# Will this change to a Trainium2 kernel pass its check?

The kernel runs 3 model parts in a row (tinyllama, hgrn, minicpm2) on the 8 cores of one Trainium2 chip. It is written with Tile and Bass and kept as a source tree under src/, which a build step joins into one file. The check builds it, runs it in the instruction-level simulator with the race detector on, and compares the outputs with a reference. The source before the change passes.

## The change

~~~diff
--- a/src/common/glu.py
+++ b/src/common/glu.py
@@ -10,12 +10,12 @@
     read = cx.dve.tick(nc.vector.tensor_tensor(tu, up, _spread(row[lo : lo + rows], blocks), ALU.mult))
     cx.hold(nc.vector, s, read)
     return read, cx.dve.tick(nc.vector.tensor_tensor(out, sg, tu, ALU.mult))
-def glu_rows(cx, out, gate, up, scale, scratch, *after):
+def glu_rows(cx, out, gate, up, gate_scale, up_scale, scratch, *after):
     nc = cx.nc
     cx.hold(nc.scalar, *after)
-    s = cx.act.tick(nc.scalar.activation(scratch, gate, ACT.Silu, scale=scale))
+    s = cx.act.tick(nc.scalar.activation(scratch, gate, ACT.Silu, scale=gate_scale))
     cx.hold(nc.vector, s, *after)
-    return s, cx.dve.tick(nc.vector.scalar_tensor_tensor(out, up, scale, scratch, ALU.mult, ALU.mult))
+    return s, cx.dve.tick(nc.vector.scalar_tensor_tensor(out, up, up_scale, scratch, ALU.mult, ALU.mult))
 def _spread(row, blocks):
     return row.unsqueeze(1).to_broadcast([row.shape[0], blocks, row.shape[1]])
 
--- a/src/minicpm2/config.py
+++ b/src/minicpm2/config.py
@@ -5,5 +5,6 @@
 ROWS = N * GROUPS
 QKV = (GROUPS + 2) * E
 FF, FF_BLOCKS, FF_ROWS = 480, 4, 120
+TILE, PART = 32, 240
 SCORE_SCALE, RESIDUAL_SCALE = 0.125, 0.194
 
--- a/src/minicpm2/ffn.py
+++ b/src/minicpm2/ffn.py
@@ -3,7 +3,7 @@
 from src.common.pipes import chain, turn
 from src.common.rows import join_halves
 from src.common.types import ACT, ALU
-from src.minicpm2.config import D, FF, FF_BLOCKS, FF_ROWS, N, OWN, RESIDUAL_SCALE
+from src.minicpm2.config import D, FF_BLOCKS, FF_ROWS, N, OWN, PART, RESIDUAL_SCALE, TILE
 from src.minicpm2.project import operand
 def ffn_in(cx, s):
     nc, p = cx.nc, s.p
@@ -11,21 +11,41 @@
     x = p.xall[1]
     joined = join_halves(cx, x[:], N, N, s.x1all)
     r = gathered_root(cx, p.cols[0:N, 0:3], x[:], 8, D, N, s.x1all)
-    banks = []
-    for h in range(2):
-        bank, free = cx.arena.wide.take()
-        m = cx.pe.tick(chain(cx, bank.f[0:N, 0:FF], [(t, w[:, k, FF * h : FF * h + FF]) for k, t in enumerate(operand(x))], {0: [*free, here, s.x1all], 8: [joined]}))
-        banks.append(bank)
+    bank, free = cx.arena.wide.take()
+    part = lambda g: bank.f[TILE * g : TILE * g + N, 0:PART]
+    cx.hold(nc.tensor, *free, here, s.x1all)
+    for k, tile in enumerate(operand(x)):
+        cx.hold(nc.tensor, *([joined] if k == 8 else ()))
+        for g in range(4):
+            inst = nc.tensor.matmul(part(g), tile, w[:, k, PART * g : PART * g + PART], start=k == 0, stop=k == 11, skip_group_check=True)
+        if k == 7:
+            scale = _spread(cx, s, r)
+    m = cx.pe.tick(inst)
     cx.stream.free("wgu3", m)
-    g, u = (b.f[0:N, 0:FF] for b in banks)
-    read, end = glu_rows(cx, p.hid[:], g, u, p.cols[0:N, 2:3], p.silu[:], m, r)
-    for b in banks:
-        cx.arena.wide.give(b, read, end)
-    bank, m = turn(cx, [(lambda h, j=j: h[0:FF_ROWS, N * j : N * j + N], p.hid[:, j:FF:FF_BLOCKS]) for j in range(FF_BLOCKS)], end)
+    for a in range(2):
+        low, high = (slice(TILE * g, TILE * g + N) for g in (a, 2 + a))
+        read, end = glu_rows(cx, p.hid[:, PART * a : PART * a + PART], part(a), part(2 + a), p.scale[low], p.scale[high], p.silu[high], m, scale)
+    cx.arena.wide.give(bank, read, end)
+    blocks = [(lambda h, b=b: h[0:FF_ROWS, N * b : N * b + N], p.hid[:, PART * (b // 2) + b % 2 : PART * (b // 2) + PART : 2]) for b in range(FF_BLOCKS)]
+    bank, m = turn(cx, blocks, end)
     cx.hold(nc.scalar, m)
     end = cx.act.tick(nc.scalar.activation(p.hT[:], bank.h[0:FF_ROWS, 0 : FF_BLOCKS * N], ACT.Copy))
     cx.arena.small.give(bank, end)
     s.hall = cx.exchange.gather("hid3", p.hall[:], p.hT[:], end)
+def shape_spread(cx, s):
+    nc, p = cx.nc, s.p
+    cx.hold(nc.vector, s.hidden_free)
+    out = p.spread[:].rearrange("k (g n) -> k g n", g=4)
+    s.spread = cx.dve.tick(nc.vector.tensor_copy(out, cx.consts.eye32[0:N, 0:TILE].unsqueeze(1).to_broadcast([N, 4, TILE])))
+def _spread(cx, s, r):
+    nc, p = cx.nc, s.p
+    bank, free = cx.arena.small.take()
+    cx.hold(nc.tensor, *free, r, s.spread)
+    m = cx.pe.tick(nc.tensor.matmul(bank.f[:, 0:1], p.spread[:], p.cols[0:N, 2:3], start=True, stop=True))
+    cx.hold(nc.scalar, m)
+    end = cx.act.tick(nc.scalar.activation(p.scale[:], bank.f[:, 0:1], ACT.Copy))
+    cx.arena.small.give(bank, end)
+    return end
 def ffn_out(cx, s):
     nc, p = cx.nc, s.p
     w, here = cx.stream.get("wd3")
--- a/src/minicpm2/plan.py
+++ b/src/minicpm2/plan.py
@@ -1,6 +1,6 @@
 from types import SimpleNamespace
 from src.common.types import F32
-from src.minicpm2.config import FF, GROUPS, N, OWN, PAIRS, ROWS
+from src.minicpm2.config import GROUPS, N, OWN, PAIRS, PART, ROWS
 def plan(cx, before):
     tile, arena = cx.arena.tile, cx.arena
     p = SimpleNamespace(junk=before.junk, y1=before.y1)
@@ -28,7 +28,7 @@
     p.p = tile("work", "prob3", [ROWS, 641])
     p.new = tile("work", "new3", [ROWS, N])
     p.pT = tile("work", "pT3", [128, 6, ROWS])
-    p.silu = tile("work", "silu3", [N, FF], F32)
-    p.hid = tile("work", "hid3", [N, FF])
+    p.silu, p.hid = tile("work", "silu3", [128, PART], F32), tile("work", "hid3", [N, 2 * PART])
+    p.scale, p.spread = tile("work", "scale3", [128, 1], F32), tile("work", "spread3", [N, 128], F32)
     return p
 
--- a/src/minicpm2/weights.py
+++ b/src/minicpm2/weights.py
@@ -2,14 +2,14 @@
 from src.common.rows import cut, paired, plain
 from src.common.stream import Load
 from src.common.types import ALU
-from src.minicpm2.config import BLOCKS, E, FF, FF_BLOCKS, FF_ROWS, GROUPS, N, OWN, QKV
+from src.minicpm2.config import BLOCKS, E, FF, FF_ROWS, GROUPS, N, OWN, QKV
 def loads(ins, until):
     cache = lambda n: [(lambda t: t[:], ins[n].rearrange("b o (p j) e -> p (b o) (j e)", j=BLOCKS))]
     qkv = []
     for n, lo, w in (("w_q", 0, OWN), ("w_k", OWN, E), ("w_v", OWN + E, E)):
         qkv += paired(ins[n], lo, w, OWN)
     small = lambda name, shape, pieces, step: Load(name, shape, cut(pieces, step))
-    down = [(lambda t: t[:].rearrange("p (c j) n -> p c (j n)", j=FF_BLOCKS), ins["w_down"].rearrange("(c p j) n -> p c (j n)", p=FF_ROWS, j=FF_BLOCKS))]
+    down = [(lambda t: t[:].rearrange("p (c j) n -> p c (j n)", j=2), ins["w_down"].rearrange("(c p j) n -> p c (j n)", p=FF_ROWS, j=2))]
     return [
         Load("k3", [128, N, BLOCKS * E], cache("k_past")),
         Load("wqkv3", [128, 12, QKV], qkv, place=("mix", 0), until=until),
--- a/src/schedule.py
+++ b/src/schedule.py
@@ -144,6 +144,7 @@
     m.y1, m.early_free, m.hidden_free = h.y1[2], [h.x1[2]], cx.pe.now()
     m_entry.entry(cx, m)
     m_project.clear_queries(cx, m)
+    m_ffn.shape_spread(cx, m)
     run(keys)
     m_warm.warm_up(cx, m, 16)
     m_project.project(cx, m)
@@ -152,11 +153,11 @@
     m_warm.warm_up(cx, m, 10)
     m_values.values(cx, m)
     m_warm.warm_up(cx, m, 16, "v3")
+    m_output.output(cx, m)
+    m_warm.warm_up(cx, m, 14, "v3")
     t_out.send_rows(cx, t, m.mixall)
-    m_output.output(cx, m)
-    m_warm.warm_up(cx, m, 14, "wgu3")
+    h_out.send_rows(cx, h, range(3))
 def decode_hidden(cx, h, m):
-    h_out.send_rows(cx, h, range(3), m.x1all)
     m_ffn.ffn_in(cx, m)
     m_warm.warm_up(cx, m, 12, "wgu3")
     arrived(cx, h.p.parts, [*h.rows, m.hall])
--- a/src/states.py
+++ b/src/states.py
@@ -14,7 +14,7 @@
     t.own = Vectors(cx, "own_g", ["g", "g+"], t_weights.own_pieces(cx, ti), cx.nc.gpsimd, step=2, shuffle=t_output.own_order)
     t.gains = Vectors(cx, "gains", range(16), t_weights.gain_pieces(ti), cx.nc.scalar, step=16, area="parts", at=0)
     t.mixed, t.x1all, t.y0T, h.mixed, h.x1all, h.parts = {}, {}, {}, {}, {}, {}
-    cx.stream = Stream(cx, order_of_loads(cx, t, h, m, ti, hi, mi))
+    cx.stream = Stream(cx, order_of_loads(cx, t, h, ti, hi, mi))
     t.p = t_plan.plan(cx)
     h.p = h_plan.plan(cx, t.p)
     m.p = m_plan.plan(cx, h.p)
@@ -28,18 +28,18 @@
     h.y0T, h.y0, h.trailed, h.done, h.gate_free = t.y0T, t.y0, [None, None], [None, None], [None, None]
     m.keys, h.rows, t.rows = {}, [], []
     return t, h, m
-def order_of_loads(cx, t, h, m, ti, hi, mi):
+def order_of_loads(cx, t, h, ti, hi, mi):
     sent = lambda name: Gate(lambda: next(iter(cx.exchange.ends(name)), None))
     gate = lambda marks, i: Gate(lambda: marks.get(i))
-    entered = Gate(lambda: getattr(m, "xall", None))
     first, down = (lambda v: (v[:-3], v[-3:]))(t_weights.loads(cx, ti))
     yu_half, yuf, wo2, h_wgu, h_wd = h_weights.loads(hi)
-    k3, wqkv3, v3, *late = m_weights.loads(mi, lambda: t.x1.get(2))
+    k3, wqkv3, v3, wo3, wgu3, wd3 = m_weights.loads(mi, lambda: t.x1.get(2))
     return [
         *first,
-        *(sent("mix2"), yu_half, yuf, *down, wo2, h_wgu, wqkv3),
+        *(gate(t.mixed, 2), yu_half, yuf, *down, wo2, h_wgu, wqkv3),
         *(gate(h.x1all, 0), h_wd),
         *(sent("x1_22"), k3, v3),
-        *(entered, *late),
+        *(sent("x3"), wo3, wgu3),
+        *(sent("mix3"), wd3),
     ]
 
~~~

## Review

The diff rewrites ffn_in in src/minicpm2/ffn.py to place four matmul groups in one bank and adds a function _spread that ffn_in calls. What do the unchanged lines of that file show about imports, hid3's readers and ffn_out's view of the gathered hidden rows?

~~~text
$ cat -n src/minicpm2/ffn.py | sed -n '1,60p'
1	from src.common.glu import glu_rows
2	from src.common.norm import gathered_root
3	from src.common.pipes import chain, turn
4	from src.common.rows import join_halves
5	from src.common.types import ACT, ALU
6	from src.minicpm2.config import D, FF, FF_BLOCKS, FF_ROWS, N, OWN, RESIDUAL_SCALE
7	from src.minicpm2.project import operand
8	def ffn_in(cx, s):
9	    nc, p = cx.nc, s.p
10	    w, here = cx.stream.get("wgu3")
11	    x = p.xall[1]
12	    joined = join_halves(cx, x[:], N, N, s.x1all)
13	    r = gathered_root(cx, p.cols[0:N, 0:3], x[:], 8, D, N, s.x1all)
14	    banks = []
15	    for h in range(2):
16	        bank, free = cx.arena.wide.take()
17	        m = cx.pe.tick(chain(cx, bank.f[0:N, 0:FF], [(t, w[:, k, FF * h : FF * h + FF]) for k, t in enumerate(operand(x))], {0: [*free, here, s.x1all], 8: [joined]}))
18	        banks.append(bank)
19	    cx.stream.free("wgu3", m)
20	    g, u = (b.f[0:N, 0:FF] for b in banks)
21	    read, end = glu_rows(cx, p.hid[:], g, u, p.cols[0:N, 2:3], p.silu[:], m, r)
22	    for b in banks:
23	        cx.arena.wide.give(b, read, end)
24	    bank, m = turn(cx, [(lambda h, j=j: h[0:FF_ROWS, N * j : N * j + N], p.hid[:, j:FF:FF_BLOCKS]) for j in range(FF_BLOCKS)], end)
25	    cx.hold(nc.scalar, m)
26	    end = cx.act.tick(nc.scalar.activation(p.hT[:], bank.h[0:FF_ROWS, 0 : FF_BLOCKS * N], ACT.Copy))
27	    cx.arena.small.give(bank, end)
28	    s.hall = cx.exchange.gather("hid3", p.hall[:], p.hT[:], end)
29	def ffn_out(cx, s):
30	    nc, p = cx.nc, s.p
31	    w, here = cx.stream.get("wd3")
32	    bank, free = cx.arena.wide.take()
33	    m = cx.pe.tick(chain(cx, bank.f[0:N, 0:OWN], [(p.hall[:, k // FF_BLOCKS, N * (k % FF_BLOCKS) : N * (k % FF_BLOCKS) + N], w[:, k, :]) for k in range(8 * FF_BLOCKS)], {0: [*free, here, s.hall]}))
34	    cx.stream.free("wd3", m)
35	    cx.hold(nc.vector, m, s.x1)
36	    end = cx.dve.tick(nc.vector.scalar_tensor_tensor(p.y2[:], bank.f[0:N, 0:OWN], RESIDUAL_SCALE, p.x1[:], ALU.mult, ALU.add))
37	    cx.arena.wide.give(bank, end)
38	    s.y2all = cx.exchange.gather("y2", p.y2all[:], p.y2[:], end)
~~~

Lines 1 to 38 show hall consumed as block k // FF_BLOCKS, N-column slice k % FF_BLOCKS. From the import at line 3: how do chain and turn take a bank, wait and return marks, and do they clear or accumulate in a way that bears on four groups started in one bank?

~~~text
$ cat -n src/common/pipes.py | sed -n '1,80p'
1	from src.common.types import ACT
2	def warm(cx, count, rhs, *after):
3	    bank, free = cx.arena.wide.take()
4	    cx.hold(cx.nc.tensor, *free, *after)
5	    for _ in range(count):
6	        inst = cx.nc.tensor.matmul(bank.f[:, 0 : rhs.shape[-1]], cx.consts.eye[:], rhs, start=True, stop=True)
7	    cx.arena.wide.give(bank, cx.pe.tick(inst))
8	def chain(cx, out, pairs, waits=None):
9	    pe, last = cx.nc.tensor, len(pairs) - 1
10	    for k, (lhsT, rhs) in enumerate(pairs):
11	        if waits and k in waits:
12	            cx.hold(pe, *waits[k])
13	        inst = pe.matmul(out, lhsT, rhs, start=k == 0, stop=k == last)
14	    return inst
15	def blocks_in_turn(cx, blocks, tiles, cut, waits, then):
16	    pe = cx.nc.tensor
17	    for last, ks in ((False, range(cut)), (True, range(cut, len(tiles)))):
18	        cx.hold(pe, *(then if last else ()))
19	        for (out, first, w), hold in zip(blocks, waits):
20	            cx.hold(pe, *(() if last else hold))
21	            for k in ks:
22	                inst = pe.matmul(out, w(k), tiles[k], start=first and k == 0, stop=k == len(tiles) - 1, skip_group_check=True)
23	            yield cx.pe.tick(inst) if last else None
24	def turn(cx, blocks, *after):
25	    pe, bank = cx.nc.tensor, cx.arena.small.take()
26	    bank, free = bank
27	    cx.hold(pe, *free, cx.consts.ready, *after)
28	    for out, in_ in blocks:
29	        k = in_.shape[0]
30	        lo = in_.base_partition()
31	        inst = pe.transpose(out(bank.h), in_, cx.consts.eye[lo : lo + k, lo : lo + k])
32	    return bank, cx.pe.tick(inst)
33	def turn_out(cx, x, width, out, gains, *after):
34	    nc, n = cx.nc, x.shape[0]
35	    widths = [min(128, width - 128 * b) for b in range(-(-width // 128))]
36	    bank, mark = turn(cx, [(lambda h, b=b, w=w: h[0:w, n * b : n * b + n], x[:, 128 * b : 128 * b + w]) for b, w in enumerate(widths)], *after)
37	    cx.hold(nc.scalar, mark)
38	    for b, w in enumerate(widths):
39	        inst = nc.scalar.activation(out[0:w, n * b : n * b + n], bank.h[0:w, n * b : n * b + n], ACT.Copy, scale=gains[0:w, b : b + 1])
40	        end = cx.act.tick(inst)
41	    cx.arena.small.give(bank, end)
42	    return end
~~~

The diff moves calls around lines 144 to 165 of src/schedule.py. In which order do the surrounding stages run, and where is hidden_free set?

~~~text
$ cat -n src/schedule.py | sed -n '100,178p'
100	    h_gates.join_columns(cx, h)
101	    run(outs[1])
102	    weave(outs[2], pause(1), t.ends[0])
103	    run(t.ends[1])
104	def keep_warm(cx, count, name="w_q"):
105	    w, here = cx.stream.get(name)
106	    warm(cx, count, w[:].rearrange("p k n -> p (k n)")[:, 0:512], here)
107	def recurrence(cx, t, h):
108	    three = range(3)
109	    h.glu_done, h.trail_free = t.glu_done, [t.down[2]]
110	    gates, h.x1s = ([f(cx, h, i) for i in three] for f in (h_gates.gates, h_output.finish))
111	    keep_warm(cx, 6, "yuf")
112	    step(gates[0])
113	    h_output.residual(cx, h, 0)
114	    h_output.residual(cx, h, 1)
115	    run(gates[0])
116	    h_output.send(cx, h, 0)
117	    step(t.ends[2])
118	    weave(gates[1], pause(5), t.ends[2])
119	    h.flow_free = t.y0[2]
120	    h_output.residual(cx, h, 2)
121	    h_output.send(cx, h, 1)
122	    keep_warm(cx, 6, "yuf")
123	    step(h.x1s[0])
124	    weave(gates[2], pause(1), h.x1s[0])
125	    h_output.send(cx, h, 2)
126	    keep_warm(cx, 6, "wo2")
127	def recurrence_feed_forward(cx, t, h):
128	    ins = [h_in.ffn_in(cx, h, i) for i in range(3)]
129	    out = lambda i, slot, *before: h_out.ffn_out(cx, h, i, slot, *cx.exchange.ends(*before))
130	    weave(ins[0], pause(1), h.x1s[1])
131	    step(h.x1s[2])
132	    weave(out(0, 0, "part"), h.x1s[2])
133	    run(ins[1])
134	    run(out(1, 1, "part"))
135	    run(ins[2])
136	    run(out(2, 0, "half0"))
137	    cx.stream.free("h_wd", cx.pe.now())
138	def decode_attention(cx, t, h, m):
139	    keys = m_cache.turn_keys(cx, m)
140	    for _ in range(5):
141	        step(keys)
142	    for i in (2, 0, 1):
143	        h_out.finish(cx, h, i)
144	    m.y1, m.early_free, m.hidden_free = h.y1[2], [h.x1[2]], cx.pe.now()
145	    m_entry.entry(cx, m)
146	    m_project.clear_queries(cx, m)
147	    run(keys)
148	    m_warm.warm_up(cx, m, 16)
149	    m_project.project(cx, m)
150	    m_warm.warm_up(cx, m, 4)
151	    m_scores.scores(cx, m)
152	    m_warm.warm_up(cx, m, 10)
153	    m_values.values(cx, m)
154	    m_warm.warm_up(cx, m, 16, "v3")
155	    t_out.send_rows(cx, t, m.mixall)
156	    m_output.output(cx, m)
157	    m_warm.warm_up(cx, m, 14, "wgu3")
158	def decode_hidden(cx, h, m):
159	    h_out.send_rows(cx, h, range(3), m.x1all)
160	    m_ffn.ffn_in(cx, m)
161	    m_warm.warm_up(cx, m, 12, "wgu3")
162	    arrived(cx, h.p.parts, [*h.rows, m.hall])
163	def arrived(cx, tiles, marks):
164	    sp = cx.nc.sync
165	    cx.hold(sp, *marks)
166	    sp.clobber_nop([sp.lower_ap(t[:]) for t in tiles])
167	def flat(tile):
168	    return tile[:].rearrange("p c n -> p (c n)")
169	def store(cx, out, tiles):
170	    for i, t in enumerate(tiles):
171	        cx.nc.sync.dma_start(out=out[128 * i : 128 * i + 128, :], in_=flat(t))
~~~

Transposes in src/common/pipes.py lines 24 to 32 go to one small bank, with the identity sliced at the input's base partition. src/schedule.py lines 144 to 157 show where shape_spread goes, after entry. Open hazards: spread3's placement and wait, send order, groups in one bank, stream order. Which tiles lie in the areas of the minicpm2 plan?

~~~text
$ cat -n src/minicpm2/plan.py | sed -n '1,40p'
1	from types import SimpleNamespace
2	from src.common.types import F32
3	from src.minicpm2.config import FF, GROUPS, N, OWN, PAIRS, ROWS
4	def plan(cx, before):
5	    tile, arena = cx.arena.tile, cx.arena
6	    p = SimpleNamespace(junk=before.junk, y1=before.y1)
7	    p.cs = tile("const", "cs3", [N, 2, 32])
8	    p.cos, p.sin = tile("const", "cosf3", [N, 64], F32), tile("const", "sinf3", [N, 64], F32)
9	    p.cols = tile("const", "cols3", [ROWS, 16], F32)
10	    p.xall = [tile("entry", f"xall3_{i}", [128, 8, 50], at=800 * i) for i in range(2)]
11	    p.mixall = tile("entry", "mixall3", [64, 8, ROWS], at=1600)
12	    p.hall = tile("entry", "hall3", [120, 8, 4 * N], at=2752)
13	    p.y2all = tile("entry", "y2all", [N, 8, OWN], at=4288)
14	    arena.reuse("early", 13312)
15	    p.xm = [tile("early", f"xm3_{i}", [128, 50]) for i in range(2)]
16	    p.res = tile("early", "res3", [N, OWN], F32)
17	    p.x1 = tile("early", "x1_3", [N, OWN], F32)
18	    p.xb = tile("early", "xb3", [N, OWN])
19	    p.mix = tile("early", "mix3", [64, GROUPS, PAIRS, 2])
20	    p.hT = tile("early", "hT3", [120, 4 * N])
21	    p.y2 = tile("early", "y2", [N, OWN])
22	    arena.reuse("work", 6144)
23	    p.first, p.second = (tile("work", n, [N, GROUPS + 1, 64], F32) for n in ("first3", "second3"))
24	    p.rot = tile("work", "rot3", [N, GROUPS + 1, 2, 64])
25	    p.v = tile("work", "v3new", [N, 64])
26	    p.k = tile("work", "k3new", [128, PAIRS])
27	    p.q = tile("work", "q3", [128, PAIRS * 78])
28	    p.p = tile("work", "prob3", [ROWS, 641])
29	    p.new = tile("work", "new3", [ROWS, N])
30	    p.pT = tile("work", "pT3", [128, 6, ROWS])
31	    p.silu = tile("work", "silu3", [N, FF], F32)
32	    p.hid = tile("work", "hid3", [N, FF])
33	    return p
~~~

shape_spread waits on hidden_free and reads eye32; the diff also changes the stream's gates. Where in src/ are hidden_free, eye32, consts.ready, early_free and the work area set or waited on?

~~~text
$ grep -rnE 'hidden_free|eye32|consts\.ready|early_free|class |"work", *[0-9]|\.area\(|areas|send_rows' src
src/minicpm2/project.py:19:    read, end = rotate(cx, [p.rot[:, :, c, :] for c in range(2)], heads, p.cos[:], p.sin[:], scale, p.first[:], p.second[:], m, r, p.ready, s.hidden_free)
src/minicpm2/project.py:33:    cx.hold_pool(s.hidden_free)
src/minicpm2/plan.py:22:    arena.reuse("work", 6144)
src/minicpm2/entry.py:14:        cx.hold_pool(*s.early_free)
src/minicpm2/entry.py:20:    cx.hold(nc.vector, r, *s.early_free)
src/schedule.py:144:    m.y1, m.early_free, m.hidden_free = h.y1[2], [h.x1[2]], cx.pe.now()
src/schedule.py:155:    t_out.send_rows(cx, t, m.mixall)
src/schedule.py:159:    h_out.send_rows(cx, h, range(3), m.x1all)
src/common/norm.py:10:    cx.hold_pool(m, cx.consts.ready)
src/common/norm.py:22:    cx.hold(nc.tensor, *free, cx.consts.ready, *after)
src/common/norm.py:23:    m = cx.pe.tick(nc.tensor.matmul(bank.f[:, 0:128], scale.to_broadcast([128, 128]), cx.consts.eye32[:], start=True, stop=True))
src/common/reduce.py:42:    cx.hold(pe, *free, arrived, cx.consts.ready)
src/common/arena.py:12:class Placed:
src/common/arena.py:18:class Bank(Placed):
src/common/arena.py:21:class Ring:
src/common/arena.py:28:class Arena:
src/common/stream.py:2:class Load:
src/common/stream.py:11:class Pad:
src/common/stream.py:14:class Gate:
src/common/stream.py:17:class Stream:
src/common/order.py:3:class Progress:
src/common/order.py:12:class Holds:
src/common/consts.py:5:class Consts:
src/common/consts.py:9:        self.eye32, self.eye = tile("const", "eye32", [128, 128], F32), tile("const", "eye", [128, 128])
src/common/consts.py:20:        here = self.load(self.eye32, np.eye(128))
src/common/consts.py:28:        self.ready = cx.dve.tick(nc.vector.tensor_copy(self.eye[:], self.eye32[:]))
src/common/vectors.py:3:class Vectors:
src/common/vectors.py:28:        cx.hold(nc.tensor, *free, here, cx.consts.ready)
src/common/pipes.py:27:    cx.hold(pe, *free, cx.consts.ready, *after)
src/common/exchange.py:3:class Exchange:
src/common/context.py:5:class Context:
src/tinyllama/ffn_out.py:34:def send_rows(cx, s, *after):
src/build.py:43:class Module:
src/build.py:112:            self.edit(n.lineno, line.index(n.name.encode(), line.index(b"class " if isinstance(n, ast.ClassDef) else b"def ", n.col_offset) + 4), n.name, self.prefix + n.name)
src/hgrn/ffn_out.py:16:def send_rows(cx, s, tiles, *after):
~~~

src/minicpm2/plan.py lines 22 to 32 put the silu3 family last in work, after a reuse with 6144. The grep listed hidden_free holds at project.py:19 and 33 and the class Arena at src/common/arena.py:28. What does reuse mean, and how do wide and small banks map onto PSUM?

~~~text
$ cat -n src/common/arena.py | sed -n '1,80p'
1	from src.common.types import BF16, F32, U8
2	AREAS = {
3	    "const": 6944,
4	    "ring": 121856,
5	    "early": 20128,
6	    "flow": 10368,
7	    "mix": 12288,
8	    "entry": 12416,
9	    "parts": 12288,
10	    "work": 16512,
11	}
12	class Placed:
13	    def __init__(self, arena, tensor):
14	        self.arena, self.tensor, self.name, self.shape = arena, tensor, tensor.name, tensor.shape
15	    def __getitem__(self, key):
16	        self.arena.touched[self.name] = self
17	        return self.tensor[key]
18	class Bank(Placed):
19	    f = property(lambda self: self[:])
20	    h = property(lambda self: self[:].bitcast(BF16))
21	class Ring:
22	    def __init__(self, banks):
23	        self.left = [(b, ()) for b in banks]
24	    def take(self):
25	        return self.left.pop(0)
26	    def give(self, bank, *marks):
27	        self.left.append((bank, marks))
28	class Arena:
29	    def __init__(self, nc, stack):
30	        self.nc, self.touched = nc, {}
31	        pad = -nc.sbuf_base % 32
32	        base = nc.sbuf_base + pad
33	        self.slab = stack.enter_context(nc.sbuf_tensor("arena", [128, pad + sum(AREAS.values())], U8))
34	        self.start, self.end, self.used = {}, {}, {}
35	        for name, size in AREAS.items():
36	            self.start[name], self.end[name], self.used[name] = base, base + size, base
37	            base += size
38	        self.banks = [Bank(self, stack.enter_context(nc.psum_tensor(f"bank{i}", [128, 512], F32))) for i in range(8)]
39	        self.small, self.wide = Ring(self.banks[0:2]), Ring(self.banks[2:8])
40	    def tile(self, area, name, shape, dtype=BF16, at=None):
41	        size = (4 if dtype == F32 else 2) * _product(shape[1:])
42	        offset = self.used[area] if at is None else self.start[area] + at
43	        assert offset + size <= self.end[area], f"{name}: {size} bytes at {offset - self.start[area]} of area {area}"
44	        if at is None:
45	            self.used[area] = -(-(offset + size) // 32) * 32
46	        return Placed(self, self.nc.alloc_sbuf_tensor_at(name, list(shape), dtype, offset=offset))
47	    def reuse(self, area, at=0):
48	        self.used[area] = self.start[area] + at
49	def _product(xs):
50	    n = 1
51	    for x in xs:
52	        n *= x
53	    return n
~~~

The two reuse calls in the minicpm2 plan need the owners before them. Which other tiles are placed in work, early, parts and entry, and which config values give N, GROUPS, PAIRS and OWN, so that the byte ranges of spread3 can be computed?

~~~text
$ grep -rnE 'tile\("(work|early|parts|entry)"|reuse\(|area\(|^(N|D|E|ROWS|OWN|PAIRS|GROUPS|BLOCKS)\b.*=|"(work|early|parts)"' src
src/states.py:15:    t.gains = Vectors(cx, "gains", range(16), t_weights.gain_pieces(ti), cx.nc.scalar, step=16, area="parts", at=0)
src/minicpm2/config.py:1:N, FIRST = 24, 104
src/minicpm2/config.py:2:D, OWN, HALF = 1536, 192, 64
src/minicpm2/config.py:4:E, GROUPS, PAIRS, BLOCKS, PAST = 64, 3, 12, 5, 640
src/minicpm2/config.py:5:ROWS = N * GROUPS
src/minicpm2/plan.py:10:    p.xall = [tile("entry", f"xall3_{i}", [128, 8, 50], at=800 * i) for i in range(2)]
src/minicpm2/plan.py:11:    p.mixall = tile("entry", "mixall3", [64, 8, ROWS], at=1600)
src/minicpm2/plan.py:12:    p.hall = tile("entry", "hall3", [120, 8, 4 * N], at=2752)
src/minicpm2/plan.py:13:    p.y2all = tile("entry", "y2all", [N, 8, OWN], at=4288)
src/minicpm2/plan.py:14:    arena.reuse("early", 13312)
src/minicpm2/plan.py:15:    p.xm = [tile("early", f"xm3_{i}", [128, 50]) for i in range(2)]
src/minicpm2/plan.py:16:    p.res = tile("early", "res3", [N, OWN], F32)
src/minicpm2/plan.py:17:    p.x1 = tile("early", "x1_3", [N, OWN], F32)
src/minicpm2/plan.py:18:    p.xb = tile("early", "xb3", [N, OWN])
src/minicpm2/plan.py:19:    p.mix = tile("early", "mix3", [64, GROUPS, PAIRS, 2])
src/minicpm2/plan.py:20:    p.hT = tile("early", "hT3", [120, 4 * N])
src/minicpm2/plan.py:21:    p.y2 = tile("early", "y2", [N, OWN])
src/minicpm2/plan.py:22:    arena.reuse("work", 6144)
src/minicpm2/plan.py:23:    p.first, p.second = (tile("work", n, [N, GROUPS + 1, 64], F32) for n in ("first3", "second3"))
src/minicpm2/plan.py:24:    p.rot = tile("work", "rot3", [N, GROUPS + 1, 2, 64])
src/minicpm2/plan.py:25:    p.v = tile("work", "v3new", [N, 64])
src/minicpm2/plan.py:26:    p.k = tile("work", "k3new", [128, PAIRS])
src/minicpm2/plan.py:27:    p.q = tile("work", "q3", [128, PAIRS * 78])
src/minicpm2/plan.py:28:    p.p = tile("work", "prob3", [ROWS, 641])
src/minicpm2/plan.py:29:    p.new = tile("work", "new3", [ROWS, N])
src/minicpm2/plan.py:30:    p.pT = tile("work", "pT3", [128, 6, ROWS])
src/minicpm2/plan.py:31:    p.silu = tile("work", "silu3", [N, FF], F32)
src/minicpm2/plan.py:32:    p.hid = tile("work", "hid3", [N, FF])
src/common/arena.py:5:    "early": 20128,
src/common/arena.py:9:    "parts": 12288,
src/common/arena.py:10:    "work": 16512,
src/common/arena.py:47:    def reuse(self, area, at=0):
src/tinyllama/config.py:2:D, OWN, NEXT, REST = 2048, 256, 192, 64
src/tinyllama/plan.py:10:    p.junk = tile("early", "junk", [128, 256], F32)
src/tinyllama/plan.py:11:    p.hT = [tile("early", f"hT{i}", [128, 16, 128]) for i in three]
src/tinyllama/plan.py:12:    p.qkT = tile("early", "qkT", [128, 3, 384])
src/tinyllama/plan.py:13:    p.v = tile("early", "v", [128, 3, 64])
src/tinyllama/plan.py:14:    p.first, p.second = (tile("early", n, [128, 5, 64], F32) for n in ("first", "second"))
src/tinyllama/plan.py:15:    p.rot = [tile("early", f"rot{i}", [128, 6, 64]) for i in range(2)]
src/tinyllama/plan.py:16:    cx.arena.reuse("early", 1024)
(68 lines in all)
~~~

The diff moves h_out.send_rows ahead of decode_hidden and drops its wait on m.x1all. src/schedule.py calls h_out.finish at line 143, and the grep lists send_rows at src/hgrn/ffn_out.py line 16. Which tiles and waits does send_rows use, and what does finish leave behind?

~~~text
$ cat -n src/hgrn/ffn_out.py | sed -n '1,60p'
1	from src.common.reduce import add_parts, groups_of, send_partial
2	from src.common.types import ALU
3	from src.hgrn.config import BLOCKS, OWN, T
4	def ffn_out(cx, s, i, slot, *free):
5	    p = s.p
6	    w, here = cx.stream.get("h_wd")
7	    hid = [p.hid[i][:, T * k : T * k + T] for k in range(BLOCKS)]
8	    early, late = s.hid[i]
9	    s.parts[i] = yield from send_partial(cx, f"half{i}", p.stage[slot], p.parts[i], groups_of(OWN), hid, [w[:, k, :] for k in range(BLOCKS)], here, early, *free, cut=2, then=[late])
10	def finish(cx, s, i):
11	    nc, p = cx.nc, s.p
12	    bank, m = add_parts(cx, p.parts[i], slice(0, T), s.parts[i])
13	    cx.hold(nc.vector, m, s.x1[i])
14	    s.y1[i] = cx.dve.tick(nc.vector.tensor_tensor(p.y1[i][:], bank.f[:, 0:OWN], p.x1[:, i, :], ALU.add))
15	    cx.arena.wide.give(bank, s.y1[i])
16	def send_rows(cx, s, tiles, *after):
17	    for i in tiles:
18	        s.rows.append(cx.exchange.gather(f"y1r{i}", s.p.parts[i][:], s.p.y1[i][:], s.y1[i], *after))
~~~

With F32 for silu3, work gives silu3 13504 to 14464, hid3 to 15424, scale3 at 15424, spread3 15456 to 15968, under 16512. src/hgrn/ffn_out.py lines 16 to 18 gather y1 into parts, now without x1all. Does a gather write peers' memory, and what orders it against their reads?

~~~text
$ cat -n src/common/exchange.py | sed -n '1,80p'
1	from src.common.order import Mark
2	from src.common.types import F32, I32
3	class Exchange:
4	    ARRIVALS = 16
5	    def __init__(self, cx):
6	        self.cx, self.sent = cx, []
7	    def gather(self, name, every, mine, *after):
8	        return self._send(name, every, mine, after, repeat="R p f -> S p R f")
9	    def scatter(self, name, every, mine, *after):
10	        return self._send(name, every, mine, after, rearrange="R p (S f) -> S p R f")
11	    def _send(self, name, every, mine, after, **pattern):
12	        cx, pool = self.cx, self.cx.nc.gpsimd
13	        arrived, done = (cx.tc.alloc_semaphore(f"{name}_{end}") for end in ("in", "out"))
14	        cx.hold(pool, *after)
15	        pool.remote_dma_broadcast_einops(every.bitcast(I32), mine.bitcast(I32), remote_sem=arrived, local_sem=done, **pattern)
16	        end = Mark(done, pool.remote_dma_broadcast_local_sem_inc)
17	        self.sent.append((name, end))
18	        return Mark(arrived, self.ARRIVALS)
19	    def open(self):
20	        cx, t = self.cx, self.cx.consts.minus_half
21	        every = cx.arena.tile("const", "hello", [128, 8, 1], F32)
22	        self.opened = self.gather("hello", every[:], t[:], cx.consts.half_ready)
23	    def ends(self, *kinds):
24	        return [end for name, end in self.sent if name.startswith(kinds)]
25	    def finish(self):
26	        self.cx.hold(self.cx.nc.gpsimd, self.opened, *self.ends(""))
~~~

The diff replaces two gates in order_of_loads of src/states.py and adds one, and the grep listed class Gate at src/common/stream.py:14. How does Stream treat a gate whose mark is not yet known, and on which engine and which ring slot does a load then wait?

~~~text
$ cat -n src/common/stream.py | sed -n '1,80p'
1	from src.common.order import Mark
2	class Load:
3	    def __init__(self, name, shape, pieces, calm=False, place=None, until=None):
4	        self.name, self.shape, self.pieces, self.calm, self.place, self.until = name, shape, pieces, calm, place, until
5	        self.after, self.freed, self.mark, self.tile = [], None, None, None
6	    def bytes(self):
7	        n = 2
8	        for x in self.shape[1:]:
9	            n *= x
10	        return -(-n // 32) * 32
11	class Pad:
12	    def __init__(self, size):
13	        self.size = size
14	class Gate:
15	    def __init__(self, mark):
16	        self.mark = mark
17	class Stream:
18	    SEMS = 14
19	    def __init__(self, cx, loads):
20	        self.cx, self.queue = cx, [x for x in loads if not isinstance(x, Pad)]
21	        self.loads = {x.name: x for x in loads if isinstance(x, Load)}
22	        self.sems = [cx.tc.alloc_semaphore(f"stream{k}") for k in range(self.SEMS)]
23	        self.calm_sems = [cx.tc.alloc_semaphore(f"calm{k}") for k in range(2)]
24	        self.counts, self.sent = {}, 0
25	        size = cx.arena.end["ring"] - cx.arena.start["ring"]
26	        head, live = 0, []
27	        for x in loads:
28	            if isinstance(x, Pad):
29	                head += x.size
30	            if not isinstance(x, Load):
31	                continue
32	            if x.place:
33	                x.tile = cx.arena.tile(x.place[0], x.name, x.shape, at=x.place[1])
34	                continue
35	            if head + x.bytes() > size:
36	                head = 0
37	            lo, hi = head, head + x.bytes()
38	            x.after = [y for a, b, y in live if a < hi and lo < b]
39	            left = [(a, min(b, lo), y) for a, b, y in live if a < lo] + [(max(a, hi), b, y) for a, b, y in live if b > hi]
40	            live = left + [(lo, hi, x)]
41	            x.tile = cx.arena.tile("ring", x.name, x.shape, at=lo)
42	            head = hi
43	    def advance(self):
44	        cx, nc = self.cx, self.cx.nc
45	        while self.queue and self._may_go(self.queue[0]):
46	            x = self.queue.pop(0)
47	            if isinstance(x, Gate):
48	                cx.hold(nc.sync, x.mark())
49	                continue
50	            if callable(x):
51	                x()
52	                continue
53	            if not x.pieces:
54	                x.mark = [m for y in x.after for m in y.freed]
55	                continue
56	            for y in x.after:
57	                cx.hold(nc.sync, *y.freed)
58	            if x.until:
59	                cx.hold(nc.sync, x.until())
60	            if x.calm:
61	                for n, piece in enumerate(x.pieces):
62	                    x.mark = [x.mark[-1] if n else None, self._send(x, [piece], self.calm_sems[n % 2])]
63	            else:
64	                self.sent += 1
65	                x.mark = self._send(x, x.pieces, self.sems[self.sent % self.SEMS])
66	    def _send(self, x, pieces, sem):
67	        sp, count = self.cx.nc.sync, self.counts.get(sem.name, 0)
68	        if count:
69	            self.cx.hold(sp, Mark(sem, count))
70	        for part, source in pieces:
71	            source = source(sp) if callable(source) else source
72	            sp.dma_start(out=part(x.tile), in_=source).then_inc(sem, 16)
73	            count += 16
74	        self.counts[sem.name] = count
75	        return Mark(sem, count)
76	    def _may_go(self, x):
77	        if isinstance(x, Gate):
78	            return x.mark() is not None
79	        return callable(x) or (x.until is None or x.until() is not None) and all(y.freed is not None for y in x.after)
80	    def get(self, name):
~~~

The 68-line list was cut before src/hgrn, so the earlier owners of spread3's bytes in work are not yet known. Which tiles does src/hgrn place there?

~~~text
$ grep -rnE '"work"|reuse\("(work|early)|"(parts|mix|flow)", |\.mixed\[|^(T|OWN|D|BLOCKS|FF|N)\b.*=' src/hgrn
src/hgrn/config.py:1:T, TILES = 128, 3
src/hgrn/config.py:2:D, OWN, HALF = 1536, 192, 64
src/hgrn/config.py:4:FF, BLOCKS = 512, 4
src/hgrn/output.py:6:    s.mixed[i] = cx.exchange.gather(f"s{i}", s.p.mixed[i][:], s.p.sm[i][:], *s.s[i])
src/hgrn/output.py:8:    pe, x = cx.nc.tensor, s.p.mixed[i]
src/hgrn/output.py:11:    cx.hold(pe, *free, here, s.mixed[i])
src/hgrn/plan.py:9:    p.mixed = [tile("parts", f"mixed2_{i}", [128, 8, 192], at=4096 * i) for i in three]
src/hgrn/plan.py:11:    p.parts = [tile("parts", f"parts2_{i}", [128, 8, 192], at=4096 * i) for i in three]
src/hgrn/plan.py:12:    p.gate = tile("work", "gate_a", [128, 3, 128], F32, at=8192), tile("work", "gate_b", [64, 3, 128], F32, at=9728)
src/hgrn/plan.py:13:    p.soft = tile("work", "soft_a", [128, 3, 128], F32, at=11264), tile("work", "soft_b", [64, 3, 128], F32, at=12800)
src/hgrn/plan.py:14:    p.hid = [tile("work", f"hid2_{i}", [128, 512], at=at) for i, at in enumerate((6144, 7168, 14336))]
src/hgrn/plan.py:15:    p.stage = [tile("work", f"stage_h{i}", [128, 8, 192], at=3072 * i) for i in range(2)]
src/hgrn/plan.py:16:    arena.reuse("early", 13312)
src/hgrn/plan.py:20:    arena.reuse("early", 17920)
src/hgrn/plan.py:22:    p.x1 = tile("flow", "x1_2", [128, 3, 192], F32, at=0)
src/hgrn/plan.py:23:    p.res = tile("flow", "res2", [128, 3, 192], F32, at=7776)
src/hgrn/plan.py:24:    p.y1 = [tile("flow", f"y1_{i}", [128, 192], at=4608 + 384 * i) for i in three]
~~~

src/hgrn/plan.py line 14 ends hid2_2 at 14336 + 1024 = 15360, below spread3 at 15456; tinyllama work tiles, mark names and Stream.get were not shown. Of the open matters, four start=True groups in one bank weigh most, since pipes.py:22 starts with a first flag. What do the docs say a start clears, and which base partitions may be used?

~~~text
$ grep -rnE 'start=True|start flag|zero region|pending|has_written|2 ?KB|tile_position|[Bb]ase partition|0, 32, 64|accumulat.*(bank|partition)' docs
(library or docs, not printed)
~~~

The docs show that a start clears has_written bits in one bank for only the 32-partition quadrants written, and that an output start at 0, 32, 64 or 96 gives the column of the tile position. The four groups are therefore separate. Work tiles of tinyllama, gate names, Stream.get and who frees v3 were not read. Does the check agree that the changed kernel passes?

## Verdict

1. ffn_in now starts four 240-column groups at partitions 0, 32, 64 and 96 of one bank. The docs put a start's clear at bank times quadrant, and N is 24, so no group clears another.
2. spread3 lies in work at 15456 to 15968 of 16512; hgrn's hid2_2 ends at 14336 + 1024 = 15360. The DVE write waits for hidden_free, a PE mark (schedule.py:144). Tinyllama's work tiles were not read, so this is open but weighs little.
3. _spread waits for r on PE and uses a small bank, so it leaves the open groups alone; glu_rows waits for its ACT mark. silu3 and up share partitions 64 or 96.
4. Hidden columns are 240a + 2i + j. The new blocks for turn and line 33 of ffn.py with the new down view, row (c, p, j) with j=2, use the same order.
5. turn (pipes.py:24-32) gets input at partition 0 and waits for end, the later DVE mark, which follows the first half on DVE.
6. Peers' parts are overwritten by y1r gathers without x1all. Pool still holds mixall just before (schedule.py:155); a peer's mix likely follows its finish matmuls in PE order.
7. A stream gate stops the queue until its mark exists, then SP waits for the mark; a name that never matches would block the queue, and the names x3 and mix3 were not read. The second v3 warm-up likely reads a ring slot not yet reused. Both remain open; the likely outcome is a pass.

Forecast: passes.

## The check

~~~text
tile_stack_tinyllama_hgrn_minicpm2.py: 46 modules, 1692 lines
Relative error of output 0 in the simulator: 4.345e-03
Relative error of output 1 in the simulator: 6.004e-03
Relative error of output 2 in the simulator: 5.919e-03
1 passed
~~~

## What the pass rests on

The check passes with relative errors of 4.345e-03, 6.004e-03 and 5.919e-03. The wait on r in _spread orders the PE read of p.cols[0:N, 2:3] after its writer. Which engine does gathered_root let write that column, and does any later PE wait before the spread matmul cover it?

~~~text
$ cat -n src/common/norm.py | sed -n '1,60p'
1	from src.common.types import ACT, ALU, AX, EPS, F32
2	def squares(cx, junk, x, out, *after):
3	    cx.hold(cx.nc.scalar, cx.squared, *after)
4	    cx.squared = cx.act.tick(cx.nc.scalar.activation(junk, x, ACT.Square, accum_out=out))
5	    return cx.squared
6	def inverse_root(cx, out, mean, ss, width, *after):
7	    nc, n = cx.nc, out.shape[0]
8	    cx.hold(nc.vector, *after)
9	    m = cx.dve.tick(nc.vector.tensor_scalar(mean, ss, 1.0 / width, EPS, ALU.mult, ALU.add))
10	    cx.hold_pool(m, cx.consts.ready)
11	    return cx.pool.tick(nc.gpsimd.tensor_tensor(out, mean, cx.consts.minus_half[0:n], ALU.pow))
12	def gathered_root(cx, cols, every, slots, width, n, *after):
13	    nc = cx.nc
14	    pitch = every.shape[2] // 2
15	    parts = every[0:n].rearrange("p c f -> p (c f)").bitcast(F32).rearrange("p (c f) -> p f c", f=pitch)[:, pitch - 1, 0:slots]
16	    cx.hold(nc.vector, *after)
17	    m = cx.dve.tick(nc.vector.tensor_reduce(cols[:, 0:1], parts, AX.X, ALU.add))
18	    return inverse_root(cx, cols[:, 2:3], cols[:, 1:2], cols[:, 0:1], width, m)
19	def row(cx, out, scale, *after):
20	    nc = cx.nc
21	    bank, free = cx.arena.small.take()
22	    cx.hold(nc.tensor, *free, cx.consts.ready, *after)
23	    m = cx.pe.tick(nc.tensor.matmul(bank.f[:, 0:128], scale.to_broadcast([128, 128]), cx.consts.eye32[:], start=True, stop=True))
24	    cx.hold(nc.scalar, m)
25	    end = cx.act.tick(nc.scalar.activation(out, bank.f[:, 0:128], ACT.Copy))
26	    cx.arena.small.give(bank, end)
27	    return end
~~~

In src/common/norm.py, line 11 writes column 2 on Pool. join_halves and operand stand around the spread matmul in ffn_in, and p.cols is shared. Which other lines in src/minicpm2 write or read p.cols, and with which columns?

~~~text
$ grep -rnE 'p\.cols|cols3' src/minicpm2
src/minicpm2/project.py:14:    r = gathered_root(cx, p.cols[0:N, 0:3], x[:], 8, D, N, s.xall)
src/minicpm2/project.py:15:    scale = p.cols[0:N, 2:3]
src/minicpm2/plan.py:9:    p.cols = tile("const", "cols3", [ROWS, 16], F32)
src/minicpm2/ffn.py:13:    r = gathered_root(cx, p.cols[0:N, 0:3], x[:], 8, D, N, s.x1all)
src/minicpm2/ffn.py:44:    m = cx.pe.tick(nc.tensor.matmul(bank.f[:, 0:1], p.spread[:], p.cols[0:N, 2:3], start=True, stop=True))
src/minicpm2/scores.py:9:    nm, sm, rs = p.cols[:, 4:7], p.cols[:, 8:11], p.cols[:, 12:13]
~~~

Pool writes p.cols[0:N, 2:3] in src/common/norm.py line 11, its mark is r, and the list for src/minicpm2 shows the same column written earlier from project.py line 14. The lines read show no other PE wait that covers Pool before the spread matmul. Does the check report a race once r leaves the hold?

The hold on r in _spread orders the PE matmul that reads p.cols[0:N, 2:3] after Pool's power instruction, src/common/norm.py line 11, which writes that column for the feed-forward norm. Without r, PE reaches the spread matmul after the matmuls of k 0 to 7, and the lines read show nothing that orders it after that Pool instruction; the joined wait comes after it. The column already holds the value from project, so the read is of written bytes, possibly stale. The race detector should object to the write and the read.

~~~diff
--- a/src/minicpm2/ffn.py
+++ b/src/minicpm2/ffn.py
@@ -40,7 +40,7 @@
 def _spread(cx, s, r):
     nc, p = cx.nc, s.p
     bank, free = cx.arena.small.take()
-    cx.hold(nc.tensor, *free, r, s.spread)
+    cx.hold(nc.tensor, *free, s.spread)
     m = cx.pe.tick(nc.tensor.matmul(bank.f[:, 0:1], p.spread[:], p.cols[0:N, 2:3], start=True, stop=True))
     cx.hold(nc.scalar, m)
     end = cx.act.tick(nc.scalar.activation(p.scale[:], bank.f[:, 0:1], ACT.Copy))
~~~

The build should succeed and the run should fail with a data race (RaceCondition) on cols3, between the Pool write of column 2 in src/common/norm.py line 11 and the PE matmul read in _spread.

~~~text
tile_stack_tinyllama_hgrn_minicpm2.py: 46 modules, 1692 lines
E   concourse.bass_interp.WorkerRaceCondition: Worker process crashed during simulation: 2 (exit code 1), 4 (exit code 1), 5 (exit code 1), 6 (exit code 1), 7 (exit code 1), 8 (exit code 1)
E   Worker 2 raised bass_rust.RaceCondition: Single-core race (core 1)
E   READ(timed_kernel/cols3_230) without proper synchronization with prior op WRITE(timed_kernel/cols3_230) which is Pool instruction #56, but this READ is only synchronized with Pool instructions through #55.
E   Prior Instruction I-3691 :  PL TensorTensor wait:S[pe]>=227 out=[dt.float32@timed_kernel/cols3_230_set+2:[[16, 24], [1, 1]]] in=[dt.float32@timed_kernel/cols3_230_set+1:[[16, 24], [1, 1]], dt.float32@timed_kernel/minus_half_99_set:[[1, 24], [1, 1]]] op=AluOpType.pow  update:S[pool]++1 layer=timed_kernel
E   Current Instruction I-3726 :  PE Matmult out=[dt.float32@bank0_set:[[512, 128], [1, 1]]] in=[dt.float32@timed_kernel/cols3_230_set+2:[[16, 24], [1, 1]], dt.float32@timed_kernel/spread3_256_set:[[128, 24], [1, 128]]] start_tensor_calc=True stop_tensor_calc=True tile_size=(32, 128) tile_position=(0, 0)  update:S[pe]++1 layer=timed_kernel
E   Prior WRITE AP: PhysicalAccessPattern(ap=[[16, 24], [1, 1]], offset=2, dtype=dt.float32, dynamic_ap_info=None, memref='timed_kernel/cols3_230', memsetref='timed_kernel/cols3_230_set', shape_register=None, bass_ap=None)
E   Current READ AP: PhysicalAccessPattern(ap=[[16, 24], [1, 1]], offset=2, dtype=dt.float32, dynamic_ap_info=None, memref='timed_kernel/cols3_230', memsetref='timed_kernel/cols3_230_set', shape_register=None, bass_ap=None)
E   Shadow view of prior WRITE:1815
E   Shadow view of current READ:1815
E   Prior Instruction Traceback:
E     File "test_sim_stack_tinyllama_hgrn_minicpm2.py", line 1161, in test_tile_stack_tinyllama_hgrn_minicpm2
E       _rtest()
E     File "test_sim_stack_tinyllama_hgrn_minicpm2.py", line 867, in test_tile_stack_tinyllama_hgrn_minicpm2
E       _ret = tile_stack_tinyllama_hgrn_minicpm2_kernel(tc, ins, outs)
E     File "src/main.py:6, in tile_stack_tinyllama_hgrn_minicpm2_kernel
E       schedule__build(tc, ins, outs)
E     File "src/schedule.py:25, in schedule__build
E       schedule__decode_hidden(cx, h, m)
E     File "src/schedule.py:161, in schedule__decode_hidden
E       minicpm2_ffn__ffn_in(cx, m)
E     File "src/minicpm2/ffn.py:13, in minicpm2_ffn__ffn_in
E       r = common_norm__gathered_root(cx, p.cols[0:minicpm2_config__N, 0:3], x[:], 8, minicpm2_config__D, minicpm2_config__N, s.x1all)
E     File "src/common/norm.py:18, in common_norm__gathered_root
E       return common_norm__inverse_root(cx, cols[:, 2:3], cols[:, 1:2], cols[:, 0:1], width, m)
E     File "src/common/norm.py:11, in common_norm__inverse_root
E       return cx.pool.tick(nc.gpsimd.tensor_tensor(out, mean, cx.consts.minus_half[0:n], common_types__ALU.pow))
E   Current Instruction Traceback:
E     File "test_sim_stack_tinyllama_hgrn_minicpm2.py", line 1161, in test_tile_stack_tinyllama_hgrn_minicpm2
E       _rtest()
E     File "test_sim_stack_tinyllama_hgrn_minicpm2.py", line 867, in test_tile_stack_tinyllama_hgrn_minicpm2
E       _ret = tile_stack_tinyllama_hgrn_minicpm2_kernel(tc, ins, outs)
E     File "src/main.py:6, in tile_stack_tinyllama_hgrn_minicpm2_kernel
E       schedule__build(tc, ins, outs)
E     File "src/schedule.py:25, in schedule__build
E       schedule__decode_hidden(cx, h, m)
E     File "src/schedule.py:161, in schedule__decode_hidden
E       minicpm2_ffn__ffn_in(cx, m)
E     File "src/minicpm2/ffn.py:22, in minicpm2_ffn__ffn_in
E       scale = minicpm2_ffn___spread(cx, s, r)
E     File "src/minicpm2/ffn.py:44, in minicpm2_ffn___spread
E       m = cx.pe.tick(nc.tensor.matmul(bank.f[:, 0:1], p.spread[:], p.cols[0:minicpm2_config__N, 2:3], start=True, stop=True))
E   caused by RuntimeError: in instruction I-3726: OpDebugInfo(OpDebugInfoData { op_name: None, tensorizer_id: None, filename: Some("tile_stack_tinyllama_hgrn_minicpm2.py"), lineno: Some(1142), bass_funcname: Some("minicpm2_ffn___spread"), kernel_name: Some("test_tile_stack_tinyllama_hgrn_minicpm2:timed_kernel"), 
E   (The other workers' errors are in this exception's `raised`, and on stderr.)
1 failed
~~~

## Why

In src/minicpm2/ffn.py, `_spread` makes PE hold r, Pool's mark for the power instruction at src/common/norm.py line 11, before its matmul reads `p.cols[0:N, 2:3]`. The changed kernel passed with that hold. With r alone removed, the run failed with a RaceCondition on `cols3`: the PE read was synchronized with Pool only through instruction #55, while the write was #56. The runs do not isolate the four groups in one wide bank, the place of `spread3` in work, the moved `send_rows` calls or the new stream gates; these held together in the passing run.

In these runs, the feed-forward scale in `cols3` held where its readers waited for Pool's mark r, ACT and DVE through `glu_rows` before the change and PE in `_spread` after it, and raced where PE's hold lacked r.

Read before the verdict: src/minicpm2/ffn.py:1-60, src/common/pipes.py:1-80, src/schedule.py:100-178, src/minicpm2/plan.py:1-40, src/common/arena.py:1-80, src/hgrn/ffn_out.py:1-60, src/common/exchange.py:1-80, src/common/stream.py:1-80.
